# Will this change to a Trainium2 kernel pass its check?

The kernel runs 3 model parts in a row (ditl, santa, persimmon) on the 8 cores of one Trainium2 chip. It is written with Tile and Bass and kept as a source tree under src/, which a build step joins into one file. The check builds it, runs it in the instruction-level simulator with the race detector on, and compares the outputs with a reference. The source before the change passes.

## The change

~~~diff
--- a/src/ditl/attention.py
+++ b/src/ditl/attention.py
@@ -9,13 +9,6 @@
     lo, free = 64 * h, 64 - 64 * h
     queries = m.q[:, h, g].rearrange("p r i -> p (r i)")
     keys = m.k[:, h].rearrange("p g r i -> p (g r i)")
-    def score(i):
-        def f(pair, b):
-            q = queries[:, i * 128 : (i + 1) * 128]
-            return nc.tensor.matmul(pair[:, b, :], q, keys[:, b * 512 : (b + 1) * 512], start=True, stop=True)
-        return f
-    def maxima(i):
-        return lambda pair: (pair.rearrange("p b f -> p (b f)"), m.mw[:, index, free + i : free + i + 1])
     def key(j):
         def f(bank):
             last = nc.tensor.matmul(bank, keys[:, j * 128 : (j + 1) * 128], queries, start=True, stop=True)
@@ -47,33 +40,41 @@
         nc.scalar.wait_ge(s.pe.sem, s.pe.up(last))
         s.act.up(nc.scalar.copy(mix[:], t))
         s.free(s.act, mix)
-    return Unit([score(i) for i in range(4)], [maxima(i) for i in range(4)], turn, shift, [key(j) for j in range(8)], weigh, norm, after if h else None)
-def half(env, m, s, g):
-    nc, read = env.nc, []
-    for p in range(2):
-        pair = env.arena.bank(2 * p, 2)
-        for b in range(2):
-            q = m.q[:, 0, 0].rearrange("p r i -> p (r i)")[:, (2 * p + b) * 128 : (2 * p + b + 1) * 128]
-            last = nc.tensor.matmul(pair[:, b, :], q, m.k[:, 0, g].rearrange("p r i -> p (r i)"), start=True, stop=True)
-        nc.vector.wait_ge(s.pe.sem, s.pe.up(last))
-        read.append(s.dve.up(nc.vector.tensor_reduce(out=m.mx[:, g, 2 * p : 2 * p + 2], in_=pair, axis=AX, op=MAX, negate=True)))
-    return read
+    return Unit(turn, shift, [key(j) for j in range(8)], weigh, norm, after if h else None)
+def maxima(env, m, s, g, step, b, i):
+    nc, pair = env.nc, env.arena.bank(2 * (step % 2), 2)
+    flat = lambda t, rows, h, part: t[rows, h, part].rearrange("p r i -> p (r i)")
+    for h in range(2):
+        rows = slice(64 * h, 64 * h + 64)
+        last = nc.tensor.matmul(pair[:, h, :], flat(m.q, rows, h, g)[:, i * 128 : (i + 1) * 128], flat(m.k, rows, h, b), start=True, stop=True)
+    nc.vector.wait_ge(s.pe.sem, s.pe.up(last))
+    return s.dve.up(nc.vector.tensor_reduce(out=m.mx[:, g, b, :, i], in_=pair, axis=AX, op=MAX, negate=True))
+def combine(env, m, s, g):
+    env.nc.vector.wait_ge(s.dve.sem, s.dve.n)
+    for h in range(2):
+        out = m.mw[:, 2 * g + h, 64 - 64 * h : 68 - 64 * h]
+        n = s.dve.up(env.nc.vector.tensor_tensor(out=out, in0=m.mx[:, g, 0, h], in1=m.mx[:, g, 1, h], op=MIN))
+    return n
+def first(env, m, s, b):
+    read = [0, 0]
+    for i in range(4):
+        env.nc.tensor.wait_ge(s.dve.sem, read[i % 2])
+        read[i % 2] = maxima(env, m, s, 0, i, b, i)
+    s.free(s.pe, m.q, m.k, *env.arena.banks(0, 2))
+    s.free(s.dve, m.mx, *env.arena.banks(0, 2))
 def early(env, m):
     with section(env, "a_early", 1) as s:
-        half(env, m, s, 0)
-        s.free(s.pe, m.q, m.k, *env.arena.banks(0, 2))
-        s.free(s.dve, m.mx, *env.arena.banks(0, 2))
+        first(env, m, s, 0)
 def run(env, m):
     nc, c = env.nc, env.consts
-    def first(s):
-        read = half(env, m, s, 1)
+    def start(s):
         qkv.last(env, m, s)
-        nc.vector.wait_ge(s.dve.sem, read[1])
-        return read, s.dve.up(nc.vector.tensor_tensor(out=m.mw[:, 0, 64:68], in0=m.mx[:, 0], in1=m.mx[:, 1], op=MIN))
+        return combine(env, m, s, 0)
     with section(env, "a_attention", 1) as s:
         p = Pipeline(env, s, cfg.SCALE)
         late = {(3, 2): lambda: mod.gate(env, m, s, 0, 2, nc.vector)}
-        p.run([unit(env, m, g, h) for g in range(2) for h in range(2)], first, late, lambda bank: warm.half(env, bank))
+        scores = [lambda u=u: maxima(env, m, s, 1, u, u % 2, u // 2) for u in range(8)]
+        p.run([unit(env, m, g, h) for g in range(2) for h in range(2)], start, scores, lambda: combine(env, m, s, 1), late, lambda bank: warm.half(env, bank))
         s.free(s.pe, m.q, m.k, m.v, m.pt, m.mw, m.mixq, c.ident, c.ones, c.blocks, *env.arena.banks(0))
         s.free(s.dve, m.q, m.mw, m.mx, m.rec, m.mixq, c.blocks, *env.arena.banks(0, 2, 6, 7))
         s.free(s.act, m.pt, *env.arena.banks(4, 5), at=max(p.freed))
--- a/src/ditl/layer.py
+++ b/src/ditl/layer.py
@@ -48,7 +48,7 @@
     warm.up(env, 14, 5)
     qkv.first(env, m)
     attention.early(env, m)
-    qkv.second(env, m)
+    qkv.second(env, m, lambda s: attention.first(env, m, s, 1))
     env.stream.behind(m.xt)
     weights.mod(env, 1)
     weights.out(env)
--- a/src/ditl/pipeline.py
+++ b/src/ditl/pipeline.py
@@ -1,9 +1,9 @@
-from src.common.types import ACT, AX, BF16, MAX
+from src.common.types import ACT, BF16
 TURNED = slice(448, 512)
+SCORES = {(0, 0): 0, (0, 2): 1, (0, 4): 2, (0, 6): 3, (1, 0): 4, (1, 1): 5, (1, 3): 6, (1, 5): 7}
 class Unit:
-    def __init__(self, scores, maxima, turn, shift, keys, weigh, norm, after=None):
-        self.scores, self.maxima, self.turn, self.shift = scores, maxima, turn, shift
-        self.keys, self.weigh, self.norm, self.after = keys, weigh, norm, after
+    def __init__(self, turn, shift, keys, weigh, norm, after=None):
+        self.turn, self.shift, self.keys, self.weigh, self.norm, self.after = turn, shift, keys, weigh, norm, after
 class Pipeline:
     def __init__(self, env, s, scale):
         self.env, self.nc, self.s, self.scale = env, env.nc, s, scale
@@ -12,21 +12,9 @@
         self.late = None
     def out(self, k):
         return self.env.arena.bank(6 + k % 2)
-    def score(self, units, k, step):
-        if k >= len(units):
-            return
-        nc, s, unit, i = self.nc, self.s, units[k], step // 2
-        pair = self.env.arena.bank(2 * (i % 2), 2)
-        if step % 2 == 0:
-            nc.tensor.wait_ge(s.dve.sem, self.read[i % 2])
-        last = unit.scores[i](pair, step % 2)
-        if step % 2:
-            nc.vector.wait_ge(s.pe.sem, s.pe.up(last))
-            src, dst = unit.maxima[i](pair)
-            self.read[i % 2] = self.maxed = s.dve.up(nc.vector.tensor_reduce(out=dst, in_=src, axis=AX, op=MAX, negate=True))
     def turn(self, unit, k):
         nc, s, t = self.nc, self.s, self.out(k)[:, TURNED].bitcast(BF16)
-        nc.tensor.wait_ge(s.dve.sem, self.maxed)
+        nc.tensor.wait_ge(s.dve.sem, self.maxed[k // 2])
         nc.tensor.wait_ge(s.act.sem, self.copied)
         nc.vector.wait_ge(s.pe.sem, s.pe.up(unit.turn(t)))
         self.ready = s.dve.up(unit.shift(t))
@@ -38,12 +26,10 @@
             nc.vector.wait_ge(s.pe.sem, s.pe.up(last))
             unit.norm(s, self.out(k))
             self.late = (unit, self.out(k), s.dve.n) if unit.after else None
-    def run(self, units, first, steps, idle):
+    def run(self, units, start, scores, combine, steps, idle):
         nc, s = self.nc, self.s
-        self.read, self.maxed = first(s)
+        self.maxed = [start(s), None]
         self.turn(units[0], 0)
-        for step in range(2):
-            self.score(units, 1, step)
         before, normed = None, [0, 0]
         for k, unit in enumerate(units):
             if k:
@@ -62,14 +48,19 @@
                     nc.tensor.wait_ge(s.act.sem, self.copied)
                     idle(6 + (k + 1) % 2)
                     self.turn(units[k + 1], k + 1)
-                self.score(units, k + 1 + (j > 5), (j + 2) % 8)
+                if (k, j) in SCORES:
+                    step = SCORES[k, j]
+                    nc.tensor.wait_ge(s.dve.sem, self.read[step % 2])
+                    self.read[step % 2] = scores[step]()
+                    if step == 7:
+                        self.maxed[1] = combine()
                 if before:
                     self.weigh(units, *before)
                     normed[before[0] % 2] = s.dve.n if before[1] == 7 else normed[before[0] % 2]
                 before = (k, j, self.freed[b])
                 if (k, j) in steps:
                     steps[k, j]()
-                elif k + 1 == len(units):
+                elif k > 1:
                     idle(0)
                 if j == 2 and self.late:
                     late, bank, count = self.late
--- a/src/ditl/plan.py
+++ b/src/ditl/plan.py
@@ -35,7 +35,7 @@
     "mw": ([128, 4, 128], BF16, A + 54 * KB + 256),
     "mixq": ([128, 8, 128], BF16, A + 55 * KB + 256),
     "rec": ([128, 4, 4], F32, A + 57 * KB + 256),
-    "mx": ([128, 2, 4], F32, A + 57 * KB + 320),
+    "mx": ([128, 2, 2, 2, 4], F32, A + 57 * KB + 320),
     "mix0": ([128, 512], BF16, A + 58 * KB),
     "mix1": ([128, 512], BF16, A + 59 * KB),
     **{f"mixes{g}": ([128, 8, 64], BF16, A + (60 + g) * KB) for g in range(2)},
--- a/src/ditl/qkv.py
+++ b/src/ditl/qkv.py
@@ -8,7 +8,6 @@
 def prepare(env, m):
     nc = env.nc
     for h, lo in ((0, 64), (1, 0)):
-        nc.vector.memset(m.q[lo : lo + 64, h], 0.0)
         nc.vector.memset(m.k[lo : lo + 64, h], 1.0)
     nc.vector.memset(m.mw[:], 0.0)
 def fold(env, m, which):
@@ -58,10 +57,12 @@
                 s.act.up(nc.scalar.activation(out, src, ACT.Identity, bias=bias))
         for up in {nc.vector: s.dve, nc.scalar: s.act}[engines[0]], {nc.vector: s.dve, nc.scalar: s.act}[engines[1]]:
             s.free(up, (m.q, m.k)[i], *self.env.arena.banks(b))
-    def values(self, b):
+    def values(self, b, between=None):
         nc, m, s, c, ps = self.nc, self.m, self.s, self.env.consts, self.env.arena.bank(b)
         nc.tensor.matmul(ps.rearrange("p (j f) -> p j f", j=4), c.ones[0:1, :], m.vrow[:].unsqueeze(1).broadcast_to([1, 4, 128]), start=True, stop=False, skip_group_check=True)
         for j in range(4):
+            if j == 2 and between:
+                between(s)
             for k in range(8):
                 for r in range(2):
                     last = nc.tensor.matmul(ps[64 * r : 64 * r + 64, 128 * j : 128 * j + 128], self.xs[:, 2 * j + r, k, :], m.wf[:, V, k, :], start=False, stop=k == 7, skip_group_check=True)
@@ -80,12 +81,12 @@
         half.turned(Q, 1, (nc.vector, nc.scalar))
         half.values(4)
         free(env, m, s, m.xs0, (0, 4))
-def second(env, m):
+def second(env, m, between):
     nc = env.nc
     with section(env, "a_qkv1", 0) as s:
         half = Half(env, m, s, 1)
-        half.turned(K, 5, (nc.vector, nc.scalar))
-        half.values(6)
+        half.turned(K, 5, (nc.scalar, nc.scalar))
+        half.values(6, between)
         free(env, m, s, m.xs1, (5, 6))
 def last(env, m, s):
     half = Half(env, m, s, 1)
~~~

## Review

The change moves the score maxima out of the per-unit pipeline into a function called in qkv.second and in the attention run, and drops a memset of m.q. What do the full lines of src/ditl/attention.py look like before the change, including unit's turn, shift and weigh?

~~~text
$ cat -n src/ditl/attention.py | sed -n '1,80p'
1	from src.ditl.pipeline import Pipeline, Unit
2	from src.common import warm
3	from src.common.section import section
4	from src.common.types import AX, BF16, MAX, MIN, MUL
5	from src.ditl import config as cfg
6	from src.ditl import mod, qkv
7	def unit(env, m, g, h):
8	    nc, c, index = env.nc, env.consts, 2 * g + h
9	    lo, free = 64 * h, 64 - 64 * h
10	    queries = m.q[:, h, g].rearrange("p r i -> p (r i)")
11	    keys = m.k[:, h].rearrange("p g r i -> p (g r i)")
12	    def score(i):
13	        def f(pair, b):
14	            q = queries[:, i * 128 : (i + 1) * 128]
15	            return nc.tensor.matmul(pair[:, b, :], q, keys[:, b * 512 : (b + 1) * 512], start=True, stop=True)
16	        return f
17	    def maxima(i):
18	        return lambda pair: (pair.rearrange("p b f -> p (b f)"), m.mw[:, index, free + i : free + i + 1])
19	    def key(j):
20	        def f(bank):
21	            last = nc.tensor.matmul(bank, keys[:, j * 128 : (j + 1) * 128], queries, start=True, stop=True)
22	            return last, bank, m.pt[:, index % 2, j, :]
23	        return f
24	    def turn(t):
25	        return nc.tensor.transpose(t, m.mw[:, index, :], c.ident[:])
26	    def shift(t):
27	        out = queries[free : free + 64].rearrange("p (b f) -> p b f", b=4)
28	        src = t[free : free + 64].unsqueeze(1).broadcast_to([64, 4, 128])
29	        return nc.vector.tensor_tensor(out=out, in0=src, in1=c.blocks[free : free + 64], op=MUL)
30	    def weigh(j, bank):
31	        for i in range(4):
32	            last = nc.tensor.matmul(bank[:, 65 * i : 65 * i + 65], m.pt[:, index % 2, j, i * 128 : (i + 1) * 128], m.v[:, j, h, :],
33	                                    start=j == 0 and i == 0, stop=j == 7, skip_group_check=True)
34	        return last
35	    def norm(s, bank):
36	        out = bank[:, 0:260].rearrange("p (t f) -> p t f", t=4)
37	        rec = m.rec[:, index, :]
38	        n = s.dve.up(nc.vector.reciprocal(rec, out[:, :, 64]))
39	        nc.vector.wait_ge(s.dve.sem, n)
40	        s.dve.up(nc.vector.tensor_tensor(out=m.mixq[:, 4 * g : 4 * g + 4, lo : lo + 64], in0=out[:, :, 0:64],
41	                                         in1=rec.unsqueeze(2).broadcast_to([128, 4, 64]), op=MUL))
42	    def after(s, bank, n):
43	        t, mix = bank.bitcast(BF16)[:, 0:512], (m.mix0, m.mix1)[g]
44	        nc.tensor.wait_ge(s.dve.sem, n)
45	        for i in range(4):
46	            last = nc.tensor.transpose(t[:, i * 128 : (i + 1) * 128], m.mixq[:, 4 * g + i, :], c.ident[:])
47	        nc.scalar.wait_ge(s.pe.sem, s.pe.up(last))
48	        s.act.up(nc.scalar.copy(mix[:], t))
49	        s.free(s.act, mix)
50	    return Unit([score(i) for i in range(4)], [maxima(i) for i in range(4)], turn, shift, [key(j) for j in range(8)], weigh, norm, after if h else None)
51	def half(env, m, s, g):
52	    nc, read = env.nc, []
53	    for p in range(2):
54	        pair = env.arena.bank(2 * p, 2)
55	        for b in range(2):
56	            q = m.q[:, 0, 0].rearrange("p r i -> p (r i)")[:, (2 * p + b) * 128 : (2 * p + b + 1) * 128]
57	            last = nc.tensor.matmul(pair[:, b, :], q, m.k[:, 0, g].rearrange("p r i -> p (r i)"), start=True, stop=True)
58	        nc.vector.wait_ge(s.pe.sem, s.pe.up(last))
59	        read.append(s.dve.up(nc.vector.tensor_reduce(out=m.mx[:, g, 2 * p : 2 * p + 2], in_=pair, axis=AX, op=MAX, negate=True)))
60	    return read
61	def early(env, m):
62	    with section(env, "a_early", 1) as s:
63	        half(env, m, s, 0)
64	        s.free(s.pe, m.q, m.k, *env.arena.banks(0, 2))
65	        s.free(s.dve, m.mx, *env.arena.banks(0, 2))
66	def run(env, m):
67	    nc, c = env.nc, env.consts
68	    def first(s):
69	        read = half(env, m, s, 1)
70	        qkv.last(env, m, s)
71	        nc.vector.wait_ge(s.dve.sem, read[1])
72	        return read, s.dve.up(nc.vector.tensor_tensor(out=m.mw[:, 0, 64:68], in0=m.mx[:, 0], in1=m.mx[:, 1], op=MIN))
73	    with section(env, "a_attention", 1) as s:
74	        p = Pipeline(env, s, cfg.SCALE)
75	        late = {(3, 2): lambda: mod.gate(env, m, s, 0, 2, nc.vector)}
76	        p.run([unit(env, m, g, h) for g in range(2) for h in range(2)], first, late, lambda bank: warm.half(env, bank))
77	        s.free(s.pe, m.q, m.k, m.v, m.pt, m.mw, m.mixq, c.ident, c.ones, c.blocks, *env.arena.banks(0))
78	        s.free(s.dve, m.q, m.mw, m.mx, m.rec, m.mixq, c.blocks, *env.arena.banks(0, 2, 6, 7))
79	        s.free(s.act, m.pt, *env.arena.banks(4, 5), at=max(p.freed))
80	        s.free(s.act, *env.arena.banks(6, 7))
~~~

The change removes the score method and alters run in src/ditl/pipeline.py. Where are self.read, self.maxed, self.copied and self.freed initialised, and which waits surround the loop in the source before the change?

~~~text
$ cat -n src/ditl/pipeline.py | sed -n '1,80p'
1	from src.common.types import ACT, AX, BF16, MAX
2	TURNED = slice(448, 512)
3	class Unit:
4	    def __init__(self, scores, maxima, turn, shift, keys, weigh, norm, after=None):
5	        self.scores, self.maxima, self.turn, self.shift = scores, maxima, turn, shift
6	        self.keys, self.weigh, self.norm, self.after = keys, weigh, norm, after
7	class Pipeline:
8	    def __init__(self, env, s, scale):
9	        self.env, self.nc, self.s, self.scale = env, env.nc, s, scale
10	        self.read, self.freed = [0, 0], [0, 0]
11	        self.tiles = self.copied = 0
12	        self.late = None
13	    def out(self, k):
14	        return self.env.arena.bank(6 + k % 2)
15	    def score(self, units, k, step):
16	        if k >= len(units):
17	            return
18	        nc, s, unit, i = self.nc, self.s, units[k], step // 2
19	        pair = self.env.arena.bank(2 * (i % 2), 2)
20	        if step % 2 == 0:
21	            nc.tensor.wait_ge(s.dve.sem, self.read[i % 2])
22	        last = unit.scores[i](pair, step % 2)
23	        if step % 2:
24	            nc.vector.wait_ge(s.pe.sem, s.pe.up(last))
25	            src, dst = unit.maxima[i](pair)
26	            self.read[i % 2] = self.maxed = s.dve.up(nc.vector.tensor_reduce(out=dst, in_=src, axis=AX, op=MAX, negate=True))
27	    def turn(self, unit, k):
28	        nc, s, t = self.nc, self.s, self.out(k)[:, TURNED].bitcast(BF16)
29	        nc.tensor.wait_ge(s.dve.sem, self.maxed)
30	        nc.tensor.wait_ge(s.act.sem, self.copied)
31	        nc.vector.wait_ge(s.pe.sem, s.pe.up(unit.turn(t)))
32	        self.ready = s.dve.up(unit.shift(t))
33	    def weigh(self, units, k, j, n):
34	        nc, s, unit = self.nc, self.s, units[k]
35	        nc.tensor.wait_ge(s.act.sem, n)
36	        last = unit.weigh(j, self.out(k))
37	        if j == 7:
38	            nc.vector.wait_ge(s.pe.sem, s.pe.up(last))
39	            unit.norm(s, self.out(k))
40	            self.late = (unit, self.out(k), s.dve.n) if unit.after else None
41	    def run(self, units, first, steps, idle):
42	        nc, s = self.nc, self.s
43	        self.read, self.maxed = first(s)
44	        self.turn(units[0], 0)
45	        for step in range(2):
46	            self.score(units, 1, step)
47	        before, normed = None, [0, 0]
48	        for k, unit in enumerate(units):
49	            if k:
50	                nc.tensor.wait_ge(s.act.sem, self.freed[self.tiles % 2])
51	                idle(4 + self.tiles % 2)
52	            nc.tensor.wait_ge(s.dve.sem, self.ready)
53	            for j in range(8):
54	                b = self.tiles % 2
55	                self.tiles += 1
56	                nc.tensor.wait_ge(s.act.sem, self.freed[b])
57	                last, src, dst = unit.keys[j](self.env.arena.bank(4 + b))
58	                nc.scalar.wait_ge(s.pe.sem, s.pe.up(last))
59	                self.freed[b] = s.act.up(nc.scalar.activation(dst, src, ACT.Exp, scale=self.scale))
60	                if j == 7 and k + 1 < len(units):
61	                    nc.tensor.wait_ge(s.dve.sem, normed[(k + 1) % 2])
62	                    nc.tensor.wait_ge(s.act.sem, self.copied)
63	                    idle(6 + (k + 1) % 2)
64	                    self.turn(units[k + 1], k + 1)
65	                self.score(units, k + 1 + (j > 5), (j + 2) % 8)
66	                if before:
67	                    self.weigh(units, *before)
68	                    normed[before[0] % 2] = s.dve.n if before[1] == 7 else normed[before[0] % 2]
69	                before = (k, j, self.freed[b])
70	                if (k, j) in steps:
71	                    steps[k, j]()
72	                elif k + 1 == len(units):
73	                    idle(0)
74	                if j == 2 and self.late:
75	                    late, bank, count = self.late
76	                    late.after(s, bank, count)
77	                    self.late, self.copied = None, s.act.n
78	        self.weigh(units, *before)
79	        for _ in range(6):
80	            idle(0)
~~~

The change alters prepare, values, second and the engines of turned in src/ditl/qkv.py. Which rows of m.q and m.k are written by turned, by which engine, and which releases follow them?

~~~text
$ cat -n src/ditl/qkv.py | sed -n '1,80p'
1	from src.common.section import section
2	from src.common.types import ACT, ADD, MUL
3	from src.ditl import mod
4	Q, K, V = range(3)
5	def load(env, m):
6	    for i, n in enumerate("qkv"):
7	        env.nc.sync.dma_start(out=m.b3[:, i, :], in_=env.ins[f"ditl_b_{n}"][:].unsqueeze(0))
8	def prepare(env, m):
9	    nc = env.nc
10	    for h, lo in ((0, 64), (1, 0)):
11	        nc.vector.memset(m.q[lo : lo + 64, h], 0.0)
12	        nc.vector.memset(m.k[lo : lo + 64, h], 1.0)
13	    nc.vector.memset(m.mw[:], 0.0)
14	def fold(env, m, which):
15	    nc, a, c, w = env.nc, env.arena, env.consts, env.stream.get("a_qkv")
16	    with section(env, "a_fold", which) as s:
17	        ps = a.bank(6)
18	        mod.first_columns(env, m, s, ps)
19	        ready = s.dve.n
20	        nc.scalar.wait_ge(s.dve.sem, ready)
21	        for k in range(8):
22	            scale = m.cols[:, k : k + 1]
23	            if k < 5:
24	                nc.vector.wait_ge(s.dve.sem, ready)
25	                s.dve.up(nc.vector.tensor_scalar(out=m.wf[:, :, k, :], in0=w[:, :, k, :], scalar1=scale, scalar2=None, op0=MUL))
26	            else:
27	                s.act.up(nc.scalar.activation(m.wf[:, :, k, :], w[:, :, k, :], ACT.Copy, scale=scale))
28	        nc.tensor.wait_ge(s.dve.sem, ready)
29	        for i in (Q, K):
30	            col = ps[:, 16 + i : 17 + i]
31	            for k in range(8):
32	                nc.tensor.matmul(col, w[:, i, k, :], m.sh[:, k : k + 1], start=k == 0, stop=False)
33	            nc.tensor.matmul(col, m.b3[0:1, i, :], c.ones[0:1, 0:1], start=False, stop=True)
34	        row = ps[0:1, 128:256]
35	        for k in range(8):
36	            nc.tensor.matmul(row, m.sh[:, k : k + 1], w[:, V, k, :], start=k == 0, stop=False)
37	        nc.vector.wait_ge(s.pe.sem, s.pe.up(nc.tensor.matmul(row, c.ones[0:1, 0:1], m.b3[0:1, V, :], start=False, stop=True)))
38	        s.dve.up(nc.vector.tensor_copy(m.qkb[:], ps[:, 16:18]))
39	        s.dve.up(nc.vector.tensor_copy(m.vrow[:], row))
40	        s.free(s.pe, w, m.z0, m.sh, m.b3, c.ones, *a.banks(6))
41	        s.free(s.dve, w, m.sh, m.cols, m.bm1, m.wf, m.qkb, m.vrow, *a.banks(6))
42	        s.free(s.act, w, m.cols, m.wf)
43	class Half:
44	    def __init__(self, env, m, s, g):
45	        self.env, self.m, self.s, self.g, self.nc, self.xs = env, m, s, g, env.nc, (m.xs0, m.xs1)[g]
46	    def turned(self, i, b, engines):
47	        nc, m, s, ps = self.nc, self.m, self.s, self.env.arena.bank(b)
48	        for k in range(8):
49	            last = nc.tensor.matmul(ps, m.wf[:, i, k, :], self.xs[:, :, k, :], start=k == 0, stop=k == 7)
50	        n = s.pe.up(last)
51	        for h, eng in enumerate(engines):
52	            rows = slice(64 * h, 64 * h + 64)
53	            out, src, bias = (m.q, m.k)[i][rows, h, self.g].rearrange("p r i -> p (r i)"), ps[rows], m.qkb[rows, i : i + 1]
54	            eng.wait_ge(s.pe.sem, n)
55	            if eng is nc.vector:
56	                s.dve.up(nc.vector.tensor_scalar_add(out, src, bias))
57	            else:
58	                s.act.up(nc.scalar.activation(out, src, ACT.Identity, bias=bias))
59	        for up in {nc.vector: s.dve, nc.scalar: s.act}[engines[0]], {nc.vector: s.dve, nc.scalar: s.act}[engines[1]]:
60	            s.free(up, (m.q, m.k)[i], *self.env.arena.banks(b))
61	    def values(self, b):
62	        nc, m, s, c, ps = self.nc, self.m, self.s, self.env.consts, self.env.arena.bank(b)
63	        nc.tensor.matmul(ps.rearrange("p (j f) -> p j f", j=4), c.ones[0:1, :], m.vrow[:].unsqueeze(1).broadcast_to([1, 4, 128]), start=True, stop=False, skip_group_check=True)
64	        for j in range(4):
65	            for k in range(8):
66	                for r in range(2):
67	                    last = nc.tensor.matmul(ps[64 * r : 64 * r + 64, 128 * j : 128 * j + 128], self.xs[:, 2 * j + r, k, :], m.wf[:, V, k, :], start=False, stop=k == 7, skip_group_check=True)
68	        nc.scalar.wait_ge(s.pe.sem, s.pe.up(last))
69	        s.act.up(nc.scalar.copy(m.v[:, 4 * self.g : 4 * self.g + 4, :, 0:64], ps.rearrange("p (j h f) -> p j h f", j=4, h=2)))
70	        s.free(s.act, m.v, *self.env.arena.banks(b))
71	def free(env, m, s, xs, banks):
72	    s.free(s.pe, m.wf, xs, m.vrow, env.consts.ones, *env.arena.banks(*banks))
73	    s.free(s.dve, m.qkb)
74	    s.free(s.act, m.qkb)
75	def first(env, m):
76	    nc = env.nc
77	    with section(env, "a_qkv0", 0) as s:
78	        half = Half(env, m, s, 0)
79	        half.turned(K, 0, (nc.vector, nc.scalar))
80	        half.turned(Q, 1, (nc.vector, nc.scalar))
~~~

The tile mx grows from 8 to 32 elements per partition in src/ditl/plan.py. Which tiles lie at the addresses after A + 57 KB + 320 bytes, and which shapes do q, k and mw have?

~~~text
$ cat -n src/ditl/plan.py | sed -n '1,80p'
1	from src.common.types import BF16, F32, KB
2	A = 4 * KB
3	TABLE = {
4	    "x": ([128, 1024], BF16, A),
5	    "xn": ([128, 1024], BF16, A + 6 * KB),
6	    **{f"{n}{g}": ([128, 512], t, A + (at + size * g) * KB) for g in range(2) for n, t, at, size in (
7	        ("x1", F32, 2, 2), ("xn", BF16, 6, 1), ("y", BF16, 10, 1), ("ffp", BF16, 38, 1), ("xl", BF16, 70, 1), ("ffs", BF16, 78, 1), ("tmp", F32, 80, 2))},
8	    **{f"gate{i}": ([128, 512], F32, A + (68 + 4 * i) * KB) for i in range(2)},
9	    "work": ([128, 64], F32, A + 8 * KB),
10	    "own": ([128, 32], F32, A + 8 * KB + 256),
11	    "cond": ([1, 128], BF16, A + 40 * KB),
12	    "th": ([1, 128], F32, A + 41 * KB),
13	    "srow": ([1, 128], BF16, A + 42 * KB),
14	    "sc": ([128, 1], BF16, A + 8 * KB + 448),
15	    "cols": ([128, 48], F32, A + 8 * KB + 480),
16	    "bmod": ([128, 64], F32, A + 8 * KB + 672),
17	    "rows": ([64, 128], BF16, A + 9 * KB + 32),
18	    "part0": ([16, 128], BF16, A + 9 * KB + 288),
19	    "part1": ([32, 128], BF16, A + 9 * KB + 544),
20	    "pt": ([128, 2, 8, 512], BF16, A + 12 * KB),
21	    "xs0": ([128, 8, 8, 64], BF16, A + 12 * KB),
22	    "xs1": ([128, 8, 8, 64], BF16, A + 20 * KB),
23	    **{f"hid{i}": ([128, 8, 128], BF16, A + (28 + 2 * i) * KB) for i in range(4)},
24	    "wf": ([128, 3, 8, 128], BF16, A + 28 * KB),
25	    "xt": ([128, 2, 8, 64], BF16, A + 34 * KB),
26	    "sh": ([128, 8], BF16, A + 36 * KB),
27	    "bm1": ([128, 2, 8], BF16, A + 36 * KB + 32),
28	    "qkb": ([128, 2], F32, A + 36 * KB + 64),
29	    "b3": ([1, 3, 128], BF16, A + 36 * KB + 128),
30	    "vrow": ([1, 128], BF16, A + 36 * KB + 896),
31	    "brow": ([128, 1024], BF16, A + 76 * KB),
32	    "q": ([128, 2, 2, 8, 64], BF16, A + 44 * KB),
33	    "k": ([128, 2, 2, 8, 64], BF16, A + 48 * KB),
34	    "v": ([128, 8, 2, 65], BF16, A + 52 * KB),
35	    "mw": ([128, 4, 128], BF16, A + 54 * KB + 256),
36	    "mixq": ([128, 8, 128], BF16, A + 55 * KB + 256),
37	    "rec": ([128, 4, 4], F32, A + 57 * KB + 256),
38	    "mx": ([128, 2, 4], F32, A + 57 * KB + 320),
39	    "mix0": ([128, 512], BF16, A + 58 * KB),
40	    "mix1": ([128, 512], BF16, A + 59 * KB),
41	    **{f"mixes{g}": ([128, 8, 64], BF16, A + (60 + g) * KB) for g in range(2)},
42	    **{f"h2{p}{g}": ([128, 8, 64], BF16, A + (62 + 2 * i + g) * KB) for i, p in enumerate(("", "p")) for g in range(2)},
43	    "z0": ([8, 2048], BF16, A + 84 * KB),
44	    "z1": ([8, 4096], BF16, A + 88 * KB),
45	}
~~~

mx holds 32 F32 values, 128 bytes, ending at 448 within the kilobyte before mix0 at A + 58 KB; turned in the changed second uses ACT twice and passes ACT to s.free twice. Hazards: the score reads m.k half 1 inside a_qkv1 with no PE wait on s.act; duplicate free; unwritten rows of q; bank 0 to 3 reuse. The section object s carries pe, dve and act counters and the method free. How does src/common/section.py enter and leave a section?

~~~text
$ cat -n src/common/section.py | sed -n '1,80p'
1	from contextlib import contextmanager
2	ENGINES = ("pe", "act", "dve", "pool", "sp")
3	class Count:
4	    def __init__(self, sem):
5	        self.sem, self.n = sem, 0
6	    def up(self, inst, by=1):
7	        inst.then_inc(self.sem, by)
8	        self.n += by
9	        return self.n
10	class Section:
11	    def __init__(self, sems, done):
12	        self.done = done
13	        for name, sem in zip(ENGINES, sems):
14	            setattr(self, name, Count(sem))
15	    def free(self, count, *tensors, at=None):
16	        self.done.setdefault((count.sem, count.n if at is None else at), []).extend(t[:] for t in tensors)
17	@contextmanager
18	def section(env, name, which=0):
19	    done = {}
20	    s = Section(env.sems[which], done)
21	    with env.tc.tile_critical(name=name, done=done):
22	        yield s
23	        for e in ENGINES:
24	            c = getattr(s, e)
25	            if c.n:
26	                done.setdefault((c.sem, c.n), [])
~~~

The change passes a callback into qkv.second from src/ditl/layer.py. What is the order of the sections a_qkv0, a_early, a_qkv1 and a_attention, and what stands between them?

~~~text
$ cat -n src/ditl/layer.py | sed -n '1,80p'
1	from src.common import bias, columns, consts, exchange, tokens, warm
2	from src.common.types import ACT, ALL
3	from src.ditl import attention, ffn, ln, mod, out, plan, qkv, weights
4	from src.santa import fold
5	from src.santa import weights as santa_weights
6	def start(env):
7	    nc, m = env.nc, env.ditl
8	    nc.scalar.preload_act_table(ACT.Tanh)
9	    runs = tokens.own_rows(env.ins["ditl_x"], env.pid)
10	    for i, eng in ((2, nc.scalar), (0, nc.sync), (1, nc.scalar), (3, nc.sync)):
11	        p, n, rows = runs[i]
12	        eng.dma_start(out=m.x[p : p + n, :], in_=rows)
13	        if i == 2:
14	            mod.load(env, m)
15	    weights.mod(env, 0)
16	    qkv.load(env, m)
17	    weights.qkv(env)
18	    mod.load_first(env, m)
19	    pack = columns.Pack(m.rows)
20	    for name in ("b_mod", "b_up"):
21	        pack.load(nc.sync, name, env.ins["ditl_" + name])
22	    bias.load(nc.sync, m.brow, [env.ins[name][:] for name in ("ditl_b_o", "ditl_b_down")])
23	    return pack
24	def run(env, load_next, load_keys):
25	    m = env.ditl = env.arena.table("a", plan.TABLE)
26	    env.nc.vector.memset(m.v[:], 1.0)
27	    landing = [getattr(m, f"{n}{g}")[:] for n in ("z", "xs", "mixes", "h2p", "ffp") for g in range(2)]
28	    with env.tc.collective(replica_groups=ALL, shared_outs=landing, sems=10) as cc:
29	        attention_half(env, cc, load_next)
30	        feed_forward_half(env, cc, load_keys)
31	def attention_half(env, cc, load_next):
32	    nc, m = env.nc, env.ditl
33	    pack = start(env)
34	    load_next(env)
35	    c = consts.build(env)
36	    mod.silu(env, m)
37	    ln.first(env, m)
38	    exchange.gather(cc, 0, m.z0[:], m.part0[:], "R i f -> S R (i f)")
39	    for g, xs in enumerate((m.xs0, m.xs1)):
40	        exchange.gather(cc, 1 + g, xs[:], m.xt[:, g], "R p k i -> S p R k i")
41	    consts.build_rest(env)
42	    ln.split(env, m)
43	    qkv.prepare(env, m)
44	    qkv.fold(env, m, 1)
45	    pack.turn(nc, env.arena.bank(7), c.ident)
46	    pack.out(nc, m.bmod[:], "b_mod", "b_up")
47	    consts.build_sums(env)
48	    warm.up(env, 14, 5)
49	    qkv.first(env, m)
50	    attention.early(env, m)
51	    qkv.second(env, m)
52	    env.stream.behind(m.xt)
53	    weights.mod(env, 1)
54	    weights.out(env)
55	    weights.up(env, range(4))
56	    weights.down(env, (0, 1))
57	    mod.second(env, m)
58	    exchange.gather(cc, 3, m.z1[:], m.part1[:], "R i f -> S R (i f)")
59	    attention.run(env, m)
60	    for g, (mix, mixes) in enumerate(((m.mix0, m.mixes0), (m.mix1, m.mixes1))):
61	        exchange.scatter(cc, 4 + g, mixes[:], mix[:], "R p (S i) -> S p R i")
62	    env.stream.behind(m.mix0)
63	    weights.down(env, (2,))
64	def feed_forward_half(env, cc, load_keys):
65	    m, stream = env.ditl, env.stream
66	    out.first(env, m, lambda s: fold.gains(env, env.santa, s))
67	    stream.behind(m.mix1)
68	    santa_weights.projections(env)
69	    out.second(env, m)
70	    weights.down(env, (3,), paced=True)
71	    load_keys(env, (1,), 2)
72	    exchange.to_partner(env, cc, 6, m.h2p0[:], m.h20[:])
73	    ffn.up(env, m, 0, 0, (0, 1), 0, {12: lambda s: out.level(env, m, s, 1)})
74	    ffn.up(env, m, 1, 0, (4, 6), 1, {8: lambda s: ln.turn(env, m, s, 1)})
75	    exchange.to_partner(env, cc, 7, m.h2p1[:], m.h21[:])
76	    fold.weights(env, env.santa)
77	    ffn.up(env, m, 0, 1, (7, 5), 2)
78	    ffn.up(env, m, 1, 1, (0, 1), 0)
79	    santa_weights.up(env, range(4), paced=True)
80	    ffn.down_partner(env, m)
~~~

The changed second passes a callback, and the function last follows it in src/ditl/qkv.py. Which tiles and banks do the remaining lines of qkv.py release, and what does last run on bank 0 to 7?

~~~text
$ cat -n src/ditl/qkv.py | sed -n '75,110p'
75	def first(env, m):
76	    nc = env.nc
77	    with section(env, "a_qkv0", 0) as s:
78	        half = Half(env, m, s, 0)
79	        half.turned(K, 0, (nc.vector, nc.scalar))
80	        half.turned(Q, 1, (nc.vector, nc.scalar))
81	        half.values(4)
82	        free(env, m, s, m.xs0, (0, 4))
83	def second(env, m):
84	    nc = env.nc
85	    with section(env, "a_qkv1", 0) as s:
86	        half = Half(env, m, s, 1)
87	        half.turned(K, 5, (nc.vector, nc.scalar))
88	        half.values(6)
89	        free(env, m, s, m.xs1, (5, 6))
90	def last(env, m, s):
91	    half = Half(env, m, s, 1)
92	    half.turned(Q, 7, (env.nc.scalar, env.nc.scalar))
93	    s.free(s.pe, m.wf, m.xs1)
94	    s.free(s.act, m.qkb)
~~~

The reads showed that second passes no act wait to PE before the callback, and that last writes q half 1 by ACT (line 92) just before the first unit. Both reads of PE, k half 1 and q half 1, stay open. Does tile_critical in the library add waits inside its body, or leave these to the author?

~~~text
$ grep -rnE 'tile_critical|race detector|race_detect|happens.before|row group|row_group' docs
(library or docs, not printed)
~~~

The grep in docs answered for tile_critical: 02-tile.md line 118 says the body is raw and that Tile puts no waits between its instructions, so the missing PE waits are the author's. What does a section with done wait for at entry, and what must done list?

~~~text
$ cat -n docs/trainium-docs/programming-models/02-tile.md | sed -n '114,172p'
(library or docs, not printed)
~~~

The docs answered that with done= Tile orders the body behind earlier work on its tensors, and later code that depends on a listed tile behind that tile's value; item 2 leaves the order inside the body to the kernel's own waits and drains. PE waits on the ACT semaphore could order the reads of k half 1 and q half 1. Where in src/ditl does PE wait on s.act?

~~~text
$ grep -rnE 'tensor\.wait_ge' src/ditl
src/ditl/mod.py:26:    nc.tensor.wait_ge(s.dve.sem, s.dve.up(own))
src/ditl/attention.py:44:        nc.tensor.wait_ge(s.dve.sem, n)
src/ditl/qkv.py:28:        nc.tensor.wait_ge(s.dve.sem, ready)
src/ditl/pipeline.py:21:            nc.tensor.wait_ge(s.dve.sem, self.read[i % 2])
src/ditl/pipeline.py:29:        nc.tensor.wait_ge(s.dve.sem, self.maxed)
src/ditl/pipeline.py:30:        nc.tensor.wait_ge(s.act.sem, self.copied)
src/ditl/pipeline.py:35:        nc.tensor.wait_ge(s.act.sem, n)
src/ditl/pipeline.py:50:                nc.tensor.wait_ge(s.act.sem, self.freed[self.tiles % 2])
src/ditl/pipeline.py:52:            nc.tensor.wait_ge(s.dve.sem, self.ready)
src/ditl/pipeline.py:56:                nc.tensor.wait_ge(s.act.sem, self.freed[b])
src/ditl/pipeline.py:61:                    nc.tensor.wait_ge(s.dve.sem, normed[(k + 1) % 2])
src/ditl/pipeline.py:62:                    nc.tensor.wait_ge(s.act.sem, self.copied)
~~~

The grep over src/ditl gave, in qkv.py, a PE wait at line 28 in a_fold and no PE wait on s.act in turned or values. The method arena.bank hands out the pairs at banks 0 and 2. Where is arena.bank defined, and how does it name the memory of a pair?

~~~text
$ grep -rnE 'def banks?\b|def table|psum|alloc_' src/common
src/common/arena.py:10:        pairs = [nc.alloc_psum_tensor(f"pair{i}", [P, 2, BANK], F32) for i in range(2)]
src/common/arena.py:11:        self.psum = [pairs[0], pairs[0], pairs[1], pairs[1], *(nc.alloc_psum_tensor(f"bank{i}", [P, 1, BANK], F32) for i in range(4, 8))]
src/common/arena.py:17:        return self.nc.alloc_sbuf_tensor_at(name, list(shape), dtype, offset=self.base + at)
src/common/arena.py:18:    def table(self, layer, rows):
src/common/arena.py:23:    def bank(self, i, n=1):
src/common/arena.py:24:        return self.psum[i][:, :, :] if n == 2 else self.psum[i][:, i % 2 if i < 4 else 0, :]
src/common/arena.py:25:    def banks(self, *which):
src/common/arena.py:26:        return list({id(self.psum[i]): self.psum[i] for i in which}.values())
src/common/stream.py:9:        self.sems = [env.tc.alloc_semaphore(f"slot{i}") for i in range(SLOTS + 3)]
src/common/stream.py:10:        self.gate, self.held = env.tc.alloc_semaphore("gate"), 0
src/common/stream.py:11:        self.paused = env.tc.alloc_semaphore("paused")
src/common/env.py:6:        self.sems = [[tc.alloc_semaphore(f"{e}{i}") for e in ENGINES] for i in range(3)]
src/common/env.py:7:        self.settled = tc.alloc_semaphore("settled")
~~~

The arena lines 10 and 11 put the pairs of banks 0 to 3 in two tensors. Does the check report the reads of k half 1 and q half 1?

## Verdict

1. The change moves the g=0, b=1 maxima into a_qkv1 at j == 2 of values, and the g=1 maxima to SCORES from (0, 0).
2. k half 1: turned(K, 5) writes it with ACT (qkv.py 58). Before, PE first read it in a_attention, behind the section's done value. Now PE reads it in the same body; maxima and values have no PE wait on s.act, first waits only on s.dve, and by 02-tile.md line 118 Tile puts no waits between the instructions of a body. The s.free calls order later work only. This likely fires.
3. q half 1: last writes it with ACT (qkv.py 92). Before, unit 2's scores began at (0, 6), behind PE waits on freed (pipeline.py 56). Now step 0 runs at (0, 0), where the PE waits on copied, freed and read have had the value 0 and ready is a DVE count. This likely fires too.
4. Closed: mx is 32 x 4 = 128 bytes, from 320 to 448, before mix0 (plan.py 38, 39).
5. Closed: without the q memset, the new matmuls read only rows 64h to 64h+63; shift writes the other 64 rows before key reads them.
6. Closed: the two row tiles write separate banks; banks 0 to 3 are reused behind read, and turn of unit 2 waits for maxed[1] before idle(0) and gate use them.
7. Closed: done takes a repeated entry, as last already does with two ACT engines.
8. The risk of step 2 weighs most: a data race on k. The detector's rule for SBUF was not read, so the report is likely.

Forecast: data race.

## The check

~~~text
tile_stack_ditl_santa_persimmon.py: 50 modules, 2234 lines
E   concourse.bass_interp.WorkerRaceCondition: Worker process crashed during simulation: 1 (exit code 1), 2 (exit code 1), 3 (exit code 1), 4 (exit code 1), 5 (exit code 1), 6 (exit code 1), 7 (exit code 1), 8 (exit code 1)
E   Worker 1 raised bass_rust.RaceCondition: Single-core race (core 0)
E   READ(timed_kernel/a_k_145) without proper synchronization with prior op WRITE(timed_kernel/a_k_145) which is Activation instruction #16, but this READ is only synchronized with Activation instructions through #15.
E   Prior Instruction I-643 : ACT Activation wait:S[DMAHOSTGEN2_88]>=16 out=[dt.bfloat16@timed_kernel/a_k_145_set+512:[[2048, 64], [1, 512]]] in=[dt.float32@bank5_set:[[512, 64], [1, 512]], dt.float32@timed_kernel/a_qkb_140_set+1:[[2, 64], [1, 1]], 1, 0] func=ActivationFunctionType.Identity  update:S[act0]++1 layer=timed_kernel
E   Current Instruction I-680 :  PE Matmult wait:S[pe1]>=6 out=[dt.float32@pair0_set:[[1024, 128], [1, 512]]] in=[dt.bfloat16@timed_kernel/a_k_145_set+512:[[2048, 64], [1, 512]], dt.bfloat16@timed_kernel/a_q_144_set:[[2048, 64], [1, 128]]] start_tensor_calc=True stop_tensor_calc=True tile_size=(64, 128) tile_position=(0, 0)  layer=timed_kernel
E   Prior WRITE AP: PhysicalAccessPattern(ap=[[2048, 64], [1, 512]], offset=512, dtype=dt.bfloat16, dynamic_ap_info=None, memref='timed_kernel/a_k_145', memsetref='timed_kernel/a_k_145_set', shape_register=None, bass_ap=None)
E   Current READ AP: PhysicalAccessPattern(ap=[[2048, 64], [1, 512]], offset=512, dtype=dt.bfloat16, dynamic_ap_info=None, memref='timed_kernel/a_k_145', memsetref='timed_kernel/a_k_145_set', shape_register=None, bass_ap=None)
E   Shadow view of prior WRITE:460
E   Shadow view of current READ:460
E   Prior Instruction Traceback:
E     File "test_sim_stack_ditl_santa_persimmon.py", line 1161, in test_tile_stack_ditl_santa_persimmon
E       _rtest()
E     File "test_sim_stack_ditl_santa_persimmon.py", line 867, in test_tile_stack_ditl_santa_persimmon
E       _ret = tile_stack_ditl_santa_persimmon_kernel(tc, ins, outs)
E     File "src/main.py:25, in tile_stack_ditl_santa_persimmon_kernel
E       schedule__run(env)
E     File "src/schedule.py:5, in schedule__run
E       ditl_layer__run(env, santa_layer__load, persimmon_weights__keys)
E     File "src/ditl/layer.py:29, in ditl_layer__run
E       ditl_layer__attention_half(env, cc, load_next)
E     File "src/ditl/layer.py:51, in ditl_layer__attention_half
E       ditl_qkv__second(env, m, lambda s: ditl_attention__first(env, m, s, 1))
E     File "src/ditl/qkv.py:88, in ditl_qkv__second
E       half.turned(ditl_qkv__K, 5, (nc.scalar, nc.scalar))
E     File "src/ditl/qkv.py:57, in turned
E       s.act.up(nc.scalar.activation(out, src, common_types__ACT.Identity, bias=bias))
E   Current Instruction Traceback:
E     File "test_sim_stack_ditl_santa_persimmon.py", line 1161, in test_tile_stack_ditl_santa_persimmon
E       _rtest()
E     File "test_sim_stack_ditl_santa_persimmon.py", line 867, in test_tile_stack_ditl_santa_persimmon
E       _ret = tile_stack_ditl_santa_persimmon_kernel(tc, ins, outs)
E     File "src/main.py:25, in tile_stack_ditl_santa_persimmon_kernel
E       schedule__run(env)
E     File "src/schedule.py:5, in schedule__run
E       ditl_layer__run(env, santa_layer__load, persimmon_weights__keys)
E     File "src/ditl/layer.py:29, in ditl_layer__run
E       ditl_layer__attention_half(env, cc, load_next)
E     File "src/ditl/layer.py:51, in ditl_layer__attention_half
E       ditl_qkv__second(env, m, lambda s: ditl_attention__first(env, m, s, 1))
E     File "src/ditl/qkv.py:89, in ditl_qkv__second
...
E     File "src/ditl/attention.py:49, in ditl_attention__maxima
E       last = nc.tensor.matmul(pair[:, h, :], flat(m.q, rows, h, g)[:, i * 128 : (i + 1) * 128], flat(m.k, rows, h, b), start=True, stop=True)
E   caused by RuntimeError: in instruction I-680: OpDebugInfo(OpDebugInfoData { op_name: None, tensorizer_id: None, filename: Some("tile_stack_ditl_santa_persimmon.py"), lineno: Some(598), bass_funcname: Some("ditl_attention__maxima"), kernel_name: Some("test_tile_stack_ditl_santa_persimmon:timed_kernel"), 
E   (The other workers' errors are in this exception's `raised`, and on stderr.)
1 failed
~~~

## Finding the cause

The run answered that the read of k half 1 is reported: PE knows ACT through instruction 15, and the write is 16. The read of q half 1 is not in the printed lines and may stand behind it. Do two PE waits on s.act, one before between(s) and one after the first turn, order both reads?

The message names a PE Matmult that reads a_k at offset 512, rows 0 to 63, against the ACT Identity write of the same bytes, ACT instruction 16, while PE is ordered with ACT only through 15. The write is from turned(K, 5) at qkv.py line 57; the read is in maxima at attention.py line 49, which the callback runs at j == 2 of values in the same section a_qkv1. No PE wait on s.act stands between them; the s.free entries order work after the section. The line of the change that set it off is the between(s) call in values. The same fault stands, by the source, in a_attention: last writes q half 1 with ACT, and scores[0] at (0, 0) makes PE read it when the PE waits on freed and copied have had only the value 0. Both writes end at s.act count 2 of their section.

~~~diff
--- a/src/ditl/pipeline.py
+++ b/src/ditl/pipeline.py
@@ -30,6 +30,7 @@
         nc, s = self.nc, self.s
         self.maxed = [start(s), None]
         self.turn(units[0], 0)
+        nc.tensor.wait_ge(s.act.sem, s.act.n)
         before, normed = None, [0, 0]
         for k, unit in enumerate(units):
             if k:
--- a/src/ditl/qkv.py
+++ b/src/ditl/qkv.py
@@ -62,6 +62,7 @@
         nc.tensor.matmul(ps.rearrange("p (j f) -> p j f", j=4), c.ones[0:1, :], m.vrow[:].unsqueeze(1).broadcast_to([1, 4, 128]), start=True, stop=False, skip_group_check=True)
         for j in range(4):
             if j == 2 and between:
+                nc.tensor.wait_ge(s.act.sem, s.act.n)
                 between(s)
             for k in range(8):
                 for r in range(2):
~~~

The race on a_k should go away, and the read of q half 1 at (0, 0) should be ordered as well. The kernel likely passes: no cycle is expected, and the values do not change.

~~~text
tile_stack_ditl_santa_persimmon.py: 50 modules, 2236 lines
Relative error of output 0 in the simulator: 2.437e-03
Relative error of output 1 in the simulator: 4.868e-03
Relative error of output 2 in the simulator: 5.099e-03
1 passed
~~~

The fix was run again with one part left out at a time (lines of the changed kernel):
- src/ditl/pipeline.py:33: needed; without it: E   concourse.bass_interp.WorkerRaceCondition: Worker process crashed during simulation: 1 (exit code 1), 2 (exit code 1), 3 (exit code 1), 4 (exit code 1), 5 (exit code 1), 6 (exit code 1), 7 (exit c
- src/ditl/qkv.py:65: needed; without it: E   concourse.bass_interp.WorkerRaceCondition: Worker process crashed during simulation: 2 (exit code 1), 3 (exit code 1), 4 (exit code 1), 5 (exit code 1), 6 (exit code 1), 7 (exit code 1), 8 (exit c

## Why

In a_qkv1, turned(K, 5) in src/ditl/qkv.py writes half 1 of tile k with ACT, and the change lets maxima in src/ditl/attention.py read it with PE at j == 2 of values, with no PE wait on s.act between. The run reported a RaceCondition on a_k: the write is ACT instruction 16, the read was synchronized with ACT only through 15. By the source, half 1 of q, written with ACT in qkv.last, has a like gap at (0, 0) of a_attention. With both waits the kernel passed; with either left out it raised WorkerRaceCondition, though that shortened output names no tile. In these runs, PE reads of ACT-written halves of k and q held in a later section than the write, or behind a PE wait on s.act that covered its count; the reported read had neither.

Read before the verdict: src/ditl/attention.py:1-80, src/ditl/pipeline.py:1-80, src/ditl/qkv.py:1-80, src/ditl/plan.py:1-80, src/common/section.py:1-80, src/ditl/layer.py:1-80, src/ditl/qkv.py:75-110, docs/trainium-docs/programming-models/02-tile.md:114-172.
